# Will this change to a Trainium2 kernel pass its check?

The kernel runs 3 model parts in a row (loftr, wavlm, wan) on the 8 cores of one Trainium2 chip. It is written with Tile and Bass and kept as a source tree under src/, which a build step joins into one file. The check builds it, runs it in the instruction-level simulator with the race detector on, and compares the outputs with a reference. The source before the change passes.

## The change

~~~diff
--- a/src/common/exchange.py
+++ b/src/common/exchange.py
@@ -5,8 +5,8 @@
         incs = [cc.remote_dma_broadcast_einops(dst, src, remote_sem=got, **how) for got, (dst, src) in zip(cc.sems, pairs)]
         for got, inc, (dst, _) in zip(cc.sems, incs, pairs):
             cc.wait_inc(got, inc, acquire=[dst])
-def gather(tc, *pairs, pattern=GATHER):
-    _sends(tc, pairs, repeat=pattern)
+def gather(tc, *pairs, pattern=GATHER, stream=None):
+    _sends(tc, pairs, stream=stream, repeat=pattern)
 def scatter(tc, *pairs, pattern=SCATTER):
     _sends(tc, pairs, rearrange=pattern)
 def quiet_gather(tc, dst, src, pattern, after):
--- a/src/common/norms.py
+++ b/src/common/norms.py
@@ -3,7 +3,7 @@
 ACT = mybir.ActivationFunctionType
 def over_tiles(ap, kt):
     return ap.unsqueeze(1).to_broadcast([ap.shape[0], kt, ap.shape[-1]])
-def center_and_scale(h, *, x, xb, ready, ones, banks, c, sq, rs, out, kt, n, eps):
+def center_and_scale(h, *, x, xb, ready, ones, banks, c, sq, rs, out, kt, n, eps, fill=lambda n: None, gaps=(3, 5)):
     nc, pe, act, dve = h.nc, h.pe, h.act, h.dve
     d = float(kt * 128)
     b0, b1 = (b[:, 0:n] for b in banks)
@@ -11,6 +11,7 @@
         ready(k)
         ins = nc.tensor.matmul(b0, lhsT=ones, rhs=xb[:, k, :], start=k == 0, stop=k == kt - 1)
     summed = pe.up(ins)
+    fill(gaps[0])
     dve.wait(pe, summed)
     centred = dve.up(nc.vector.scalar_tensor_tensor(c, over_tiles(b0, kt), -1.0 / d, x, ALU.mult, ALU.add))
     act.wait(dve, centred)
@@ -19,6 +20,7 @@
     for k in range(kt):
         ins = nc.tensor.matmul(b1, lhsT=ones, rhs=sq[:, k, :], start=k == 0, stop=k == kt - 1)
     act.wait(pe, pe.up(ins))
+    fill(gaps[1])
     scale = rsqrt(h, rs, b1, 1.0 / d, eps)
     dve.wait(act, scale)
     return dve.up(nc.vector.tensor_tensor(out, c, over_tiles(rs, kt), ALU.mult))
--- a/src/common/warm.py
+++ b/src/common/warm.py
@@ -3,4 +3,9 @@
     for _ in range(count):
         ins = h.nc.tensor.matmul(bank[:, :], lhsT=k["ident"][:, :], rhs=rhs, start=True, stop=True)
     return h.pe.up(ins)
+def filler(h, k, bank):
+    def fill(count):
+        if count:
+            warm(h, k, bank, count)
+    return fill
 
--- a/src/loftr/attend.py
+++ b/src/loftr/attend.py
@@ -1,20 +1,21 @@
 from concourse import mybir
-from src.loftr.config import HEADS, KT, N, NA, PAIRS
+from src.loftr.config import KT, N, NA
 ALU, ACT = mybir.AluOpType, mybir.ActivationFunctionType
 BF16 = mybir.dt.bfloat16
-def inside(h, k, t, q):
+def inside(h, k, t):
     nc, pe, dve = h.nc, h.pe, h.dve
-    pe.wait(dve, q)
     mask = k["causal"][:, :].unsqueeze(1).to_broadcast([N, 6, N])
     for part in range(2):
         bank = h.bank[4 + part]
-        for i in range(3):
-            p = part * 3 + i
-            ins = nc.tensor.matmul(
-                bank[0:N, i * 160 : (i + 1) * 160], lhsT=t["l_kT"][:, p, :], rhs=t["l_qbd"][:, p, :, :], start=True, stop=True
-            )
+        for i in range(6):
+            head = part * 6 + i
+            for name, cols in (("l_qa", slice(0, NA)), ("l_qb", slice(NA, N))):
+                ins = nc.tensor.matmul(
+                    bank[0:N, i * N + cols.start : i * N + cols.stop], lhsT=t["l_kT"][:, head // 2, :], rhs=t[name][:, head, cols],
+                    start=True, stop=True,
+                )
         dve.wait(pe, pe.up(ins))
-        out = t["l_sm"][:, part * 6 : part * 6 + 6, :]
+        out = t["l_sm"][:, part * 6 : part * 6 + 6, 0:N]
         have = dve.up(nc.vector.tensor_tensor(out, bank[0:N, 0:480].rearrange("p (a n) -> p a n", n=N), mask, ALU.mult))
     return have
 def before(h, k, t):
@@ -33,17 +34,11 @@
         bank = h.bank[2 + part]
         for i in range(6):
             head = part * 6 + i
-            pair, hh = divmod(head, 2)
             out = bank[:, i * 65 : (i + 1) * 65]
-            nc.tensor.matmul(out[0:N], lhsT=t["l_sm"][:, head, :], rhs=t["l_v1"][:, head, :], start=True, stop=False, skip_group_check=True)
-            nc.tensor.matmul(
-                out[0:NA], lhsT=t["l_qbd"][:, pair, hh, 0:NA], rhs=t["l_pab"][:, pair * 65 : pair * 65 + 65],
-                start=False, stop=False, skip_group_check=True,
-            )
-            ins = nc.tensor.matmul(
-                out[NA:N], lhsT=t["l_qbd"][:, pair, hh, NA:N], rhs=t["l_pab"][:, 390 + pair * 65 : 390 + pair * 65 + 65],
-                start=False, stop=True, skip_group_check=True,
-            )
+            pab = t["l_pab"][:, :].rearrange("p (b k e) -> p b k e", b=2, e=65)
+            nc.tensor.matmul(out, lhsT=t["l_sm"][:, head, :], rhs=t["l_v1"][:, head, :], start=True, stop=False)
+            nc.tensor.matmul(out, lhsT=t["l_qa"][:, head, :], rhs=pab[:, 0, head // 2, :], start=False, stop=False)
+            ins = nc.tensor.matmul(out, lhsT=t["l_qb"][:, head, :], rhs=pab[:, 1, head // 2, :], start=False, stop=True)
         dve.wait(pe, pe.up(ins))
         src = bank[0:N, 0:390].rearrange("p (a e) -> p a e", e=65)
         den = t["l_rs"][0:N, part * 6 : part * 6 + 6]
--- a/src/loftr/close.py
+++ b/src/loftr/close.py
@@ -1,5 +1,6 @@
 from concourse import mybir
 from src.common import matmul, norms
+from src.common.warm import filler
 from src.loftr.config import B_M, EPS, G_M, KT, N
 ALU, ACT = mybir.AluOpType, mybir.ActivationFunctionType
 BF16 = mybir.dt.bfloat16
@@ -12,12 +13,13 @@
     x1 = dve.up(nc.vector.tensor_tensor(t["l_x1"][:, :, :], h.bank[5][:, 0:480].rearrange("p (k n) -> p k n", n=N), t["l_xT"][:, :, :], ALU.add))
     act.wait(dve, x1)
     return x1, act.up(nc.scalar.copy(t["l_x1b"][:, :, :], t["l_x1"][:, :, :]))
-def second_norm(h, k, t, x1b):
+def second_norm(h, k, t, x1b, between):
     norms.center_and_scale(
         h, x=t["l_x1"][:, :, :], xb=t["l_x1b"], ready=lambda i: i or h.pe.wait(h.act, x1b), ones=k["ones"][:, :],
         banks=(h.bank[1], h.bank[2]), c=t["l_c"][:, :, :], sq=t["l_sq"][:, :, :], rs=t["l_rs"][:, :],
-        out=t["l_n"][:, :, :], kt=KT, n=N, eps=EPS,
+        out=t["l_n"][:, :, :], kt=KT, n=N, eps=EPS, fill=filler(h, k, h.bank[3]), gaps=(3, 0),
     )
+    between()
     return norms.gain_and_bias(h, x=t["l_n"], out=t["l_h"], gain=k["vecs"][:, G_M : G_M + KT], bias=k["vecs"][:, B_M : B_M + KT], kt=KT)
 def feed_forward(h, k, t, have):
     nc, pe, act, dve = h.nc, h.pe, h.act, h.dve
--- a/src/loftr/front.py
+++ b/src/loftr/front.py
@@ -55,10 +55,9 @@
     act.wait(dve, low)
     up = act.up(nc.scalar.activation(e[:, :], e[:, :], ACT.Exp))
     dve.wait(act, up)
-    for rows, out in outs:
-        shape = dict(n=N)
-        z = bank[rows, 0:480].rearrange("p (k n) -> p k n", **shape)
-        x = e[rows, :].rearrange("p (k n) -> p k n", **shape)
+    for rows, out, cols in outs:
+        z = bank[rows, 0:480].rearrange("p (k n) -> p k n", n=N)[:, :, cols]
+        x = e[rows, :].rearrange("p (k n) -> p k n", n=N)[:, :, cols]
         ins = nc.vector.scalar_tensor_tensor(out, z, 1.0, x, ALU.add, ALU.max)
     return dve.up(ins)
 def _weights(h, s, name):
@@ -75,7 +74,7 @@
     matmul.bias_cols(nc, h.bank[3][:, 0:480], t["l_bias"][0:6, 1, :], k["pick80"], 6, N)
     keys = pe.up(matmul.weight_cols(nc, h.bank[3], t["l_wk"], hT, range(KT), 6, N, wait=_weights(h, s, "k")))
     vals = pe.up(matmul.token_rows(nc, h.bank[4:6], hT, t["l_wv"], t["l_bv"], k["ones"], KT, N, 384, wait=_weights(h, s, "v")))
-    kT = feature_map(h, h.bank[3], keys, t["l_e1"], [(slice(0, 128), t["l_kT"][:, :, :])])
+    kT = feature_map(h, h.bank[3], keys, t["l_e1"], [(slice(0, 128), t["l_kT"][:, :, :], slice(0, N))])
     act.wait(pe, vals)
     for part in range(2):
         src = h.bank[4 + part][0:N, 0:384].rearrange("p (a b) -> p a b", b=64)
@@ -85,10 +84,12 @@
     nc, pe = h.nc, h.pe
     matmul.bias_cols(nc, h.bank[6][:, 0:480], t["l_bias"][0:6, 0, :], k["pick80"], 6, N)
     qs = pe.up(matmul.weight_cols(nc, h.bank[6], t["l_wq"], t["l_h"], range(KT), 6, N))
-    return feature_map(
-        h, h.bank[6], qs, t["l_e2"],
-        [(slice(0, 64), t["l_qbd"][0:64, :, 0, :]), (slice(64, 128), t["l_qbd"][64:128, :, 1, :])],
-    )
+    outs = []
+    for half in range(2):
+        rows = slice(half * 64, half * 64 + 64)
+        for name, cols in (("l_qa", slice(0, NA)), ("l_qb", slice(NA, N))):
+            outs.append((rows, t[name][rows, half : 12 : 2, cols], cols))
+    return feature_map(h, h.bank[6], qs, t["l_e2"], outs)
 def states(h, k, t, kT, v1):
     nc, pe, act, dve = h.nc, h.pe, h.act, h.dve
     pe.wait(dve, kT)
--- a/src/loftr/layer.py
+++ b/src/loftr/layer.py
@@ -2,12 +2,15 @@
 from src.common.warm import warm
 from src.common.lanes import GELU, LN_EXP
 from src.loftr import attend, close, front
+from src.wan import crosskv
 def _names(t, *names):
     return [t["l_" + n] for n in names]
 def opening(h, s, k, t, ins):
     nc = h.nc
     with h.section("loftr_front", [*s.ring, s.small, s.rows]):
-        nc.gpsimd.memset(t["l_qbd"][:, :, :, :], 0.0)
+        nc.gpsimd.memset(t["l_qa"][:, :, :], 0.0)
+        nc.gpsimd.memset(t["l_qb"][:, :, :], 0.0)
+        nc.gpsimd.memset(t["l_sm"][:, :, 80:128], 0.0)
         zeroed = h.pool.up(nc.gpsimd.memset(t["l_v1"][:, :, :], 1.0))
         front.loads(h, s, k, t, ins)
         h.table(LN_EXP)
@@ -33,30 +36,38 @@
         h.dve.holds(*_names(t, "xT", "c", "sq", "rs", "n", "h", "kT", "e1", "v1", "send"), *used)
         h.dve.holds(*(k[n] for n in ("ident", "ones", "vecs")))
         h.act.holds(*_names(t, "c", "sq", "e1", "v1", "knat", "send", "n", "h"), k["vecs"], *used)
-        h.pool.holds(t["l_qbd"], *(k[n] for n in ("flip", "swap", "causal", "pick80", "pick64", "earlier", "every", "percore", "cols", "table", "eye")))
+        h.pool.holds(*_names(t, "qa", "qb", "sm"), *(k[n] for n in ("flip", "swap", "causal", "pick80", "pick64", "earlier", "every", "percore", "cols", "table", "eye")))
+def queries(h, k, t):
+    with h.section("loftr_queries"):
+        front.queries(h, k, t)
+        warm(h, k, h.bank[3], 4)
+        h.pe.holds(*_names(t, "wq", "h", "bias"), k["ident"], k["pick80"], h.bank[6], h.bank[3])
+        h.act.holds(t["l_e2"])
+        h.dve.holds(*_names(t, "e2", "qa", "qb"), h.bank[6])
 def inside(h, k, t):
     with h.section("loftr_inside"):
-        attend.inside(h, k, t, front.queries(h, k, t))
-        vectors.turn(h, k["vecs"], t["l_vrows"], 12, 24, k["ident"], h.bank[7])
-        warm(h, k, h.bank[3], 4)
-        h.pe.holds(*_names(t, "kT", "qbd", "vrows", "wq", "h", "bias"), k["ident"], k["pick80"], *h.bank[3:8])
-        h.act.holds(t["l_e2"])
-        h.dve.holds(*_names(t, "sm", "e2", "qbd"), k["causal"], k["vecs"], *h.bank[4:8])
+        attend.inside(h, k, t)
+        vectors.turn(h, k["vecs"], t["l_vrows"], 12, 24, k["ident"], h.bank[6])
+        h.pe.holds(*_names(t, "kT", "qa", "qb", "vrows"), k["ident"], *h.bank[4:7])
+        h.dve.holds(t["l_sm"], k["causal"], k["vecs"], *h.bank[4:7])
 def prefix(h, k, t):
     with h.section("loftr_prefix"):
         attend.before(h, k, t)
-        warm(h, k, h.bank[7], 10)
-        h.pe.holds(t["l_got"], k["earlier"], k["every"], k["ident"], *h.bank[0:2], h.bank[7])
+        h.pe.holds(t["l_got"], k["earlier"], k["every"], *h.bank[0:2])
         h.act.holds(t["l_pre"], h.bank[0])
         h.dve.holds(t["l_pre"], h.bank[1])
-def closing(h, k, t):
+def closing(h, k, t, n):
     with h.section("loftr_close"):
+        counts = []
+        banks = [h.bank[3], h.bank[4]]
         mixed = attend.mix(h, k, t)
         x1, x1b = close.project(h, k, t, mixed)
-        have = close.second_norm(h, k, t, x1b)
+        have = close.second_norm(h, k, t, x1b, lambda: counts.extend(crosskv.project(h, k, n, banks)))
         h.table(GELU)
+        crosskv.store(h, n, banks, counts)
+        h.pe.holds(n["n_memT"], n["n_wckv"], n["n_bckv"], at=counts[1])
         y = close.feed_forward(h, k, t, have)
-        h.pe.holds(*_names(t, "sm", "v1", "qbd", "pab", "mix", "mixT", "x1b", "sq", "h", "hid", "wo", "wup", "wdown", "bias"), *h.bank)
+        h.pe.holds(*_names(t, "sm", "v1", "qa", "qb", "pab", "mix", "mixT", "x1b", "sq", "h", "hid", "wo", "wup", "wdown", "bias"), *h.bank)
         h.pe.holds(*(k[n] for n in ("ident", "ones", "pick80")))
         h.dve.holds(*_names(t, "rs", "mix", "x1", "xT", "c", "sq", "n", "h", "y"), k["vecs"], *h.bank)
         h.act.holds(*_names(t, "mixT", "x1", "x1b", "c", "sq", "hid", "n", "h"), k["vecs"], *h.bank)
--- a/src/loftr/plan.py
+++ b/src/loftr/plan.py
@@ -19,14 +19,15 @@
     ("l_kT", [128, 6, 80], BF16, "AC", 9472),
     ("l_e1", [128, 480], F32, "AC", 10432),
     ("l_e2", [128, 480], F32, "AC", 12352),
-    ("l_qbd", [128, 6, 2, 80], BF16, "AC", 14272),
+    ("l_qa", [128, 12, 128], BF16, "WM", 0),
+    ("l_qb", [128, 12, 128], BF16, "WM", 3072),
     ("l_v1", [80, 12, 65], BF16, "AC", 16192),
     ("l_knat", [80, 768], BF16, "AC", 17760),
     ("l_send", [128, 780], BF16, "AC", 19296),
     ("l_got", [128, 780], BF16, "AC", 26496),
     ("l_pre", [128, 780], BF16, "AC", 28064),
     ("l_pab", [128, 780], BF16, "AC", 29632),
-    ("l_sm", [80, 12, 80], BF16, "AC", 33344),
+    ("l_sm", [80, 12, 128], BF16, "WM", 6144),
     ("l_x1", [128, 6, 80], F32, "AC", 36864),
     ("l_mix", [80, 768], BF16, "AC", 10432),
     ("l_mixT", [128, 6, 80], BF16, "AC", 12352),
--- a/src/schedule.py
+++ b/src/schedule.py
@@ -37,23 +37,24 @@
         loftr_front.later_loads(s, l, ins, ("o",))
     wavlm.zeros(h, k, w)
     exchange.scatter(tc, (l["l_got"][:, :], l["l_send"][:, :]), pattern=exchange.ROWS)
-    loftr.inside(h, k, l)
-    wan.mem_columns(h, k, n)
+    loftr.queries(h, k, l)
     with h.section("small_wavlm", [s.late]):
         wavlm_loads.small_loads(h, s.late, nc.scalar, k, w, ins)
     loftr.prefix(h, k, l)
     exchange.scatter(tc, (l["l_pab"][:, :], l["l_pre"][:, :]), pattern=exchange.ROWS)
-    wan.cross_project(h, k, n)
+    loftr.inside(h, k, l)
+    wan.mem_columns(h, k, n)
     with h.section("small_wan", [s.late]):
         wan_loads.vector_rows(h, s.late, nc.scalar, k["rows2"], ins)
     with s.block(h, "stream_wavlm", gate=l["l_pab"]):
         loftr_front.later_loads(s, l, ins, ("mup", "mdown"))
-        wavlm_loads.loads(s, w, ins)
-        wan_loads.slot_columns(h, s, n, ins)
+        wavlm_loads.loads(s, w, ins, ("k", "v", "q"))
+    loftr.closing(h, k, l, n)
+    with s.block(h, "stream_wavlm_o"):
+        wavlm_loads.loads(s, w, ins, ("o",))
     exchange.quiet_gather(
         tc, n["n_kv2g"][:, :, :, :, :].rearrange("p t a r c -> p (t a) r c"), flat(n["n_kvs2"], "p t a c -> p (t a) c"),
         "R p j c -> S p j R c", l["l_pab"][:, :])
-    loftr.closing(h, k, l)
     wavlm.vector_table(h, k, w)
     wan.cond(h, k, n)
     wavlm.project(h, s, k, w, l["l_y"], l["l_y"][:, :, 0:NA])
@@ -69,39 +70,41 @@
         wan_loads.late_small(h, s.late, nc.sync, n, ins)
     exchange.gather(tc, *((flat(w[f"w_xg{c}"]), flat3(w[f"w_nb{c}"])) for c in range(2)))
     wan.modulation(h, k, n)
-    exchange.gather(tc, (n["n_modg"][:, :].rearrange("p (r c) -> p r c", r=8), n["n_msend"][:, :]))
+    exchange.gather(tc, (n["n_modg"][:, :].rearrange("p (r c) -> p r c", r=8), n["n_msend"][:, :]), stream="mod")
     exchange.quiet_gather(tc, y0_all[:, :, :], l["l_ynat"][:, :], "R p f -> S R p f", w["w_xg1"][:, :, :, :])
-    with s.block(h, "stream_cross", gate=w["w_xg1"]):
-        wan_loads.square(s, n, ins, "cq", range(0, 3))
+    with s.block(h, "stream_slots", gate=w["w_xg1"]):
+        wan_loads.slot_columns(h, s, n, ins)
+        wan_loads.square(s, n, ins, "cq", range(0, 1))
     wavlm.feed_forward(h, k, w)
     exchange.scatter(tc, *((flat(w[f"w_parts{c}"]), flat(w[f"w_part{c}"])) for c in range(2)))
     wan.spread(h, k, n)
     wan.fold(h, n, range(0, 6))
     wan.keep_warm(h, k, 8)
     with s.block(h, "stream_o", gate=w["w_parts1"]):
-        wan_loads.square(s, n, ins, "o", range(0, 3))
+        wan_loads.square(s, n, ins, "cq", range(1, 3))
     wavlm.finish(h, k, w)
     wan.input_norm(h, k, n, w)
     exchange.gather(tc, (flat(n["n_ng"]), flat3(n["n_wn"])))
     wan.rope_tables(h, k, n)
     with s.block(h, "stream_cq", gate=n["n_ng"]):
         wan_loads.square(s, n, ins, "cq", range(3, 4))
-        wan_loads.square(s, n, ins, "o", range(3, 4))
-        wan_loads.square(s, n, ins, "co", range(0, 1))
+        wan_loads.square(s, n, ins, "o", range(0, 1))
     wan.keep_warm(h, k, 8)
     wan.queries_keys(h, k, n)
     exchange.gather(tc, (n["n_sg"][:, :], n["n_srow"][:, :]), pattern="R p f -> S (R p) f")
     wan.values_rope(h, k, n)
     wan.keep_warm(h, k, 6, bank=5)
     with s.block(h, "stream_co", gate=n["n_sg"]):
-        wan_loads.square(s, n, ins, "co", range(1, 4))
+        wan_loads.square(s, n, ins, "o", range(1, 4))
+        wan_loads.square(s, n, ins, "co", range(0, 2))
     wan.self_attention(h, k, n)
     exchange.scatter(tc, (flat(n["n_recv"]), flat(n["n_send"])))
     wan.keep_warm(h, k, 10)
     wan.zeros(h, n)
     wavlm.rows_out(h, k, w)
     wan.token_stages(h, k, n, w)
-    with s.block(h, "stream_ffn"):
+    with s.block(h, "stream_ffn", gate=n["n_recv"]):
+        wan_loads.square(s, n, ins, "co", range(2, 4))
         wan_loads.feed_forward(s, n, ins)
     exchange.gather(tc, *((flat(n[f"n_hg{c}"]), flat3(n[f"n_h3{c}"])) for c in range(4)))
     exchange.quiet_gather(tc, y1_all[:, :, :], w["w_ynat"][:, :], "R p f -> S R p f", n["n_hg3"][:, :, :, :])
--- a/src/wan/crosskv.py
+++ b/src/wan/crosskv.py
@@ -19,16 +19,21 @@
         have = lane.up(copy(t["n_memT"][:, b * 4 : b * 4 + 4, :], view.rearrange("p (k r) -> p k r", r=256)))
         pe.wait(lane, have)
 def project(h, k, t, banks):
-    nc, pe, act, dve = h.nc, h.pe, h.act, h.dve
+    nc, pe = h.nc, h.pe
+    counts = []
     for tt, bank in enumerate(banks):
         out = bank[:, 0:384]
         nc.tensor.matmul(out, lhsT=k["ones"][0:1, :], rhs=t["n_bckv"][0:1, :], start=True, stop=False)
         for kk in range(12):
             ins = nc.tensor.matmul(out, lhsT=t["n_memT"][:, kk, tt * 128 : tt * 128 + 128], rhs=t["n_wckv"][:, kk, :], start=False, stop=kk == 11)
-        done = pe.up(ins)
+        counts.append(pe.up(ins))
+    return counts
+def store(h, t, banks, counts):
+    nc, act, dve = h.nc, h.act, h.dve
+    for tt, bank in enumerate(banks):
         lane, copy = (act, nc.scalar.copy) if tt else (dve, nc.vector.tensor_copy)
-        lane.wait(pe, done)
-        lane.up(copy(t["n_kvs2"][:, tt, :, :], out.rearrange("p (a c) -> p a c", a=2)))
+        lane.wait(h.pe, counts[tt])
+        lane.holds(t["n_kvs2"], at=lane.up(copy(t["n_kvs2"][:, tt, :, :], bank[:, 0:384].rearrange("p (a c) -> p a c", a=2))))
 def keys(h, k, t, banks):
     nc, pe, act, dve = h.nc, h.pe, h.act, h.dve
     vecs = k["vecs2"]
--- a/src/wan/layer.py
+++ b/src/wan/layer.py
@@ -26,12 +26,6 @@
         h.pe.holds(*_names(t, "mem", "memT"), k["ident"], *h.bank[0:3])
         h.act.holds(t["n_memT"], h.bank[1])
         h.dve.holds(t["n_memT"], h.bank[0], h.bank[2])
-def cross_project(h, k, t):
-    with h.section("wan_cross_project"):
-        crosskv.project(h, k, t, h.bank[3:5])
-        h.pe.holds(*_names(t, "memT", "wckv", "bckv"), k["ones"], *h.bank[3:5])
-        h.act.holds(t["n_kvs2"], h.bank[4])
-        h.dve.holds(t["n_kvs2"], h.bank[3])
 def cross_keys(h, k, t):
     with h.section("wan_keys"):
         crosskv.keys(h, k, t, h.bank[0:3])
--- a/src/wan/tokens.py
+++ b/src/wan/tokens.py
@@ -1,6 +1,7 @@
 import math
 from concourse import mybir
 from src.common import attend, matmul, norms
+from src.common.warm import filler
 from src.wan.config import D, EPS, GATE1, KT, N, SCALE, SCALE2, SHIFT2
 ALU, ACT = mybir.AluOpType, mybir.ActivationFunctionType
 def tiles(bank, n=N):
@@ -107,7 +108,7 @@
     norms.center_and_scale(
         h, x=t["n_x3"][:, :, :], xb=t["n_x3b"], ready=lambda i: i % 6 or h.pe.wait(h.act, x3b[i // 6]), ones=k["ones"][:, :],
         banks=(h.bank[6], h.bank[7]), c=t["n_c"][:, :, :], sq=t["n_sq"][:, :, :], rs=t["n_rs"][:, :],
-        out=t["n_n"][:, :, :], kt=KT, n=N, eps=EPS,
+        out=t["n_n"][:, :, :], kt=KT, n=N, eps=EPS, fill=filler(h, k, h.bank[5]), gaps=(5, 8),
     )
     return norms.gain_and_bias(
         h, x=t["n_n"], out=None, gain=t["n_mods"][:, SCALE2 : SCALE2 + 12], bias=t["n_mods"][:, SHIFT2 : SHIFT2 + 12], kt=KT,
--- a/src/wavlm/close.py
+++ b/src/wavlm/close.py
@@ -1,5 +1,6 @@
 from concourse import mybir
 from src.common import ffn, matmul, norms
+from src.common.warm import filler
 from src.wavlm.config import B_A, B_M, EPS, G_A, G_M, KT, N
 ALU = mybir.AluOpType
 BF16 = mybir.dt.bfloat16
@@ -7,7 +8,7 @@
     norms.center_and_scale(
         h, x=t[x][:, :, :], xb=t[xb], ready=lambda i: i or h.pe.wait(h.act, count), ones=k["ones"][:, :],
         banks=(h.bank[6], h.bank[7]), c=t["w_c"][:, :, :], sq=t["w_sq"][:, :, :], rs=t["w_rs"][:, :],
-        out=t["w_c"][:, :, :], kt=KT, n=N, eps=EPS,
+        out=t["w_c"][:, :, :], kt=KT, n=N, eps=EPS, fill=filler(h, k, h.bank[2]),
     )
     return norms.gain_and_bias(h, x=t["w_c"], out=t[out], gain=k["vecs2"][:, gain : gain + KT], bias=k["vecs2"][:, bias : bias + KT], kt=KT)
 def project(h, k, t, x):
--- a/src/wavlm/qkv.py
+++ b/src/wavlm/qkv.py
@@ -3,8 +3,8 @@
 from src.common.stream import weight_view
 from src.wavlm.config import KT, N
 ALU, ACT = mybir.AluOpType, mybir.ActivationFunctionType
-def loads(s, t, ins):
-    for name in ("k", "v", "q", "o"):
+def loads(s, t, ins, names):
+    for name in names:
         s.halves(("w", name), t["w_w" + name], ins["wavlm_w_" + name], parts=1)
 def ffn_loads(s, t, ins):
     for name in ("up", "down"):
~~~

## Review

The diff places the new l_qa and l_qb, and l_sm, in area WM at offsets 0, 3072 and 6144 in src/loftr/plan.py. Which other tiles are placed in WM, at which offsets, and where are the area and its size declared?

~~~text
$ grep -rnE '"WM"|WM\b' src
src/wan/plan.py:13:    ("n_wckv", [128, 12, 384], BF16, "WM", 18432),
src/wan/plan.py:20:    ("n_kv2g", [128, 2, 2, 8, 192], BF16, "WM", 0),
src/wan/plan.py:21:    ("n_k2T", [128, 12, 256], BF16, "WM", 12288),
src/wan/plan.py:37:    ("n_cs", [128, 2, 768], BF16, "WM", 24576),
src/wan/plan.py:46:    ("n_pT", [128, 4, 768], BF16, "WM", 18432),
src/wan/plan.py:68:    ("n_hid", [112, 5, 512], BF16, "WM", 18432),
src/wan/plan.py:71:    ("n_yall", [128, 8, 768], BF16, "WM", 0),
src/common/arena.py:3:SIZES = dict(W1=73728, W2=46080, WM=27648, WF=9216, CK=16384, AC=38912)
~~~

WM also holds n_kv2g at 0, n_k2T at 12288 and n_wckv at 18432, so n_kv2g, [128, 2, 2, 8, 192] in BF16 or 12288 bytes, covers the new l_qa, l_qb and l_sm. Its first writer is the quiet_gather of the diff's src/schedule.py hunk. How does src/common/exchange.py order a remote arrival against the receiver's earlier readers?

~~~text
$ cat -n src/common/exchange.py | sed -n '1,50p'
1	ALL = [list(range(8))]
2	GATHER, SCATTER, ROWS = "R p f -> S p R f", "R p S f -> S p R f", "R (S p) f -> S (R p) f"
3	def _sends(tc, pairs, stream=None, **how):
4	    with tc.collective(replica_groups=ALL, shared_outs=[dst for dst, _ in pairs], sems=len(pairs), stream=stream) as cc:
5	        incs = [cc.remote_dma_broadcast_einops(dst, src, remote_sem=got, **how) for got, (dst, src) in zip(cc.sems, pairs)]
6	        for got, inc, (dst, _) in zip(cc.sems, incs, pairs):
7	            cc.wait_inc(got, inc, acquire=[dst])
8	def gather(tc, *pairs, pattern=GATHER):
9	    _sends(tc, pairs, repeat=pattern)
10	def scatter(tc, *pairs, pattern=SCATTER):
11	    _sends(tc, pairs, rearrange=pattern)
12	def quiet_gather(tc, dst, src, pattern, after):
13	    pool = tc.nc.gpsimd
14	    gate = pool.keepalive_nop([pool.lower_ap(after)])
15	    with tc.issue_after(gate.ins):
16	        _sends(tc, [(dst, src)], stream="quiet", repeat=pattern)
~~~

src/common/exchange.py shows quiet_gather sending on stream "quiet" behind a keepalive_nop on l_pab, and each send declares shared_outs. The diff also adds stream="mod". Where in lib/concourse are collective, shared_outs and stream defined?

~~~text
$ grep -rnE 'shared_outs|issue_after|def collective|def wait_inc|stream: *(str|Optional)|streams?\[' lib/concourse
(library or docs, not printed)
~~~

The grep, cut at 40 of 74 lines, pointed among other places to lib/concourse/tile.py at 671, 692 and 727, the last of them wait_inc. Nothing yet says whether the exchange waits for receivers. What do the lines around 665 to 740 of that file say about shared_outs, entry ordering and stream?

~~~text
$ cat -n lib/concourse/tile.py | sed -n '664,742p'
(library or docs, not printed)
~~~

The lines read in lib/concourse/tile.py mention an entry barrier; they name no dependency of the signals on shared_outs, nor stream, so both stay open. The diff lengthens n_memT's life into loftr.closing and loads slot_columns later. Which addresses do the src/wan/plan.py tiles near n_wckv and n_kv2g take?

~~~text
$ cat -n src/wan/plan.py | sed -n '4,76p'
4	    *((f"n_wo{q}", [128, 3, 1536], BF16, "W1", 9216 * q) for q in range(4)),
5	    *((f"n_wcq{q}", [128, 3, 1536], BF16, "W1", 36864 + 9216 * q) for q in range(4)),
6	    *((f"n_wco{q}", [128, 3, 1536], BF16, "W2", 9216 * q) for q in range(4)),
7	    ("n_wup", [128, 12, 560], BF16, "W1", 0),
8	    ("n_wdown", [112, 5, 1536], BF16, "W1", 13440),
9	    *((f"n_hg{c}", [128, 8, 3, 64], BF16, "W1", 36864 + 3072 * c) for c in range(4)),
10	    *((f"n_part{c}", [128, 8, 3, 64], BF16, "W1", 49152 + 3072 * c) for c in range(4)),
11	    *((f"n_parts{c}", [128, 8, 3, 64], BF16, "W1", 61440 + 3072 * c) for c in range(4)),
12	    ("n_raw", [128, 12, 3, 256], BF16, "W1", 0),
13	    ("n_wckv", [128, 12, 384], BF16, "WM", 18432),
14	    ("n_wf", [128, 6, 6, 128], BF16, "WF", 0),
15	    ("n_mem", [128, 2, 1536], BF16, "W2", 36864),
16	    ("n_memT", [128, 12, 256], BF16, "W2", 27648),
17	    ("n_junk", [128, 1536], BF16, "W1", 66048),
18	    ("n_junk32", [128, 2, 3, 128], F32, "W2", 30720),
19	    ("n_kvs2", [128, 2, 2, 192], BF16, "AC", 31232),
20	    ("n_kv2g", [128, 2, 2, 8, 192], BF16, "WM", 0),
21	    ("n_k2T", [128, 12, 256], BF16, "WM", 12288),
22	    ("n_modg", [128, 72], F32, "CK", 15456),
23	    ("n_mods", [128, 72], F32, "CK", 15744),
24	    ("n_sc", [128, 12], BF16, "CK", 16032),
25	    ("n_mod0", [128, 12], BF16, "CK", 16064),
26	    ("n_bslot", [128, 8], F32, "CK", 16096),
27	    ("n_btmp", [128, 6], F32, "CK", 16320),
28	    ("n_msend", [128, 9], F32, "CK", 16160),
29	    ("n_gg", [128, 12], F32, "CK", 16224),
30	    ("n_r2", [128, 2], F32, "CK", 16288),
31	    ("n_bias", [12, 4, 128], BF16, "CK", 7264),
32	    ("n_bckv", [1, 384], BF16, "CK", 5152),
33	    ("n_wn", [128, 6, 64], BF16, "AC", 29888),
34	    ("n_ng", [128, 8, 6, 64], BF16, "W2", 18432),
35	    ("n_csn", [128, 12, 64], BF16, "W1", 64512),
36	    ("n_dup", [128, 12, 128], BF16, "W2", 24576),
37	    ("n_cs", [128, 2, 768], BF16, "WM", 24576),
38	    ("n_kq", [128, 1792], BF16, "AC", 0),
39	    ("n_rot", [128, 1792], BF16, "AC", 3584),
40	    ("n_sqr", [128, 2, 512], BF16, "AC", 7168),
41	    ("n_t1", [128, 2, 512], BF16, "AC", 9216),
42	    ("n_t2", [128, 2, 512], BF16, "AC", 33472),
43	    ("n_rk", [128, 512], F32, "AC", 11264),
44	    ("n_p", [128, 3, 512], BF16, "AC", 13312),
45	    ("n_v", [128, 4, 256], BF16, "AC", 16384),
46	    ("n_pT", [128, 4, 768], BF16, "WM", 18432),
47	    ("n_srow", [1, 1024], BF16, "AC", 25280),
48	    ("n_sg", [8, 1024], BF16, "AC", 31424),
49	    ("n_neg", [128, 6], F32, "AC", 23296),
50	    ("n_tot", [128, 6], F32, "AC", 23328),
51	    ("n_rq", [128, 6], F32, "AC", 23360),
52	    ("n_send", [128, 8, 2, 64], BF16, "AC", 18432),
53	    ("n_recv", [128, 8, 2, 64], BF16, "AC", 20480),
54	    ("n_mixB", [128, 4, 64], BF16, "AC", 22784),
55	    ("n_x2", [128, 12, 64], F32, "W2", 36864),
56	    ("n_x2b", [128, 12, 64], BF16, "W2", 39936),
57	    ("n_x3", [128, 12, 64], F32, "W2", 41472),
58	    ("n_x3b", [128, 12, 64], BF16, "W2", 44544),
59	    ("n_q2p", [128, 6, 4, 64], BF16, "AC", 0),
60	    ("n_p2", [128, 6, 256], BF16, "AC", 3072),
61	    ("n_pT2", [128, 12, 128], BF16, "AC", 6144),
62	    ("n_cmix", [128, 12, 64], BF16, "AC", 9216),
63	    ("n_c", [128, 12, 64], F32, "AC", 10752),
64	    ("n_sq", [128, 12, 64], BF16, "AC", 13824),
65	    ("n_n", [128, 12, 64], BF16, "AC", 15360),
66	    *((f"n_h3{c}", [128, 3, 64], BF16, "AC", 16896 + 384 * c) for c in range(4)),
67	    ("n_rs", [128, 64], F32, "AC", 22528),
68	    ("n_hid", [112, 5, 512], BF16, "WM", 18432),
69	    ("n_y", [128, 12, 64], BF16, "AC", 0),
70	    ("n_ynat", [128, 768], BF16, "AC", 3072),
71	    ("n_yall", [128, 8, 768], BF16, "WM", 0),
72	]
~~~

n_memT fills W2 27648 to 33792, n_kvs2 lies at AC 31232, n_wco2 and n_wco3 at W2 18432 to 36864, n_raw at W1 0. The schedule hunk now loads co 2 and 3 after wan.token_stages in trace order, and the src/wan/tokens.py hunk adds a filler on bank 5. Which sections and banks do src/wan/layer.py's token stages hold, and where is co read?

~~~text
$ cat -n src/wan/layer.py | sed -n '16,95p'
16	        mod.columns(h, k, t, h.bank[7])
17	        h.pe.holds(*_names(t, "wmod", "sc"), h.bank[7])
18	        h.dve.holds(t["n_msend"], k["vecs2"], h.bank[7])
19	def keep_warm(h, k, count, bank=7):
20	    with h.section("warm"):
21	        warm(h, k, h.bank[bank], count)
22	        h.pe.holds(k["ident"], h.bank[bank])
23	def mem_columns(h, k, t):
24	    with h.section("wan_mem"):
25	        crosskv.turn_mem(h, k, t, h.bank[0:3])
26	        h.pe.holds(*_names(t, "mem", "memT"), k["ident"], *h.bank[0:3])
27	        h.act.holds(t["n_memT"], h.bank[1])
28	        h.dve.holds(t["n_memT"], h.bank[0], h.bank[2])
29	def cross_project(h, k, t):
30	    with h.section("wan_cross_project"):
31	        crosskv.project(h, k, t, h.bank[3:5])
32	        h.pe.holds(*_names(t, "memT", "wckv", "bckv"), k["ones"], *h.bank[3:5])
33	        h.act.holds(t["n_kvs2"], h.bank[4])
34	        h.dve.holds(t["n_kvs2"], h.bank[3])
35	def cross_keys(h, k, t):
36	    with h.section("wan_keys"):
37	        crosskv.keys(h, k, t, h.bank[0:3])
38	        h.pe.holds(t["n_kv2g"], k["ident"], *h.bank[0:3])
39	        h.act.holds(*_names(t, "kv2g", "junk", "r2", "gg", "k2T"), *h.bank[0:3])
40	        h.dve.holds(*_names(t, "kv2g", "gg", "r2", "k2T"), k["vecs2"], *h.bank[0:3])
41	def spread(h, k, t):
42	    with h.section("wan_spread"):
43	        mod.slot_bias(h, k, t, h.bank[5], mod.spread(h, t))
44	        h.pe.holds(*_names(t, "raw", "mod0"), h.bank[5])
45	        h.dve.holds(*_names(t, "mod0", "modg", "mods", "bslot", "btmp"), k["vecs2"], k["percore"], h.bank[5])
46	def fold(h, t, rows):
47	    with h.section("wan_fold"):
48	        mod.fold(h, t, rows)
49	        h.act.holds(*_names(t, "raw", "mods", "junk32"))
50	        h.dve.holds(*_names(t, "raw", "mods", "wf", "junk32"))
51	def rope_tables(h, k, t):
52	    with h.section("wan_tables"):
53	        rope.tables(h, k, t, h.bank[4:6])
54	        h.pe.holds(t["n_dup"], k["ident"], *h.bank[4:6])
55	        h.act.holds(t["n_cs"], h.bank[5])
56	        h.dve.holds(*_names(t, "csn", "dup", "cs"), h.bank[4])
57	def input_norm(h, k, t, w):
58	    with h.section("wan_input"):
59	        close.input_norm(h, k, t, w, lambda i: None)
60	        h.pe.holds(w["w_y"], w["w_sq"], k["ones"], *h.bank[6:8])
61	        h.act.holds(w["w_c"], w["w_sq"], w["w_rs"], h.bank[7])
62	        h.dve.holds(w["w_y"], w["w_c"], w["w_rs"], t["n_wn"], *h.bank[6:8])
63	def queries_keys(h, k, t):
64	    with h.section("wan_qk"):
65	        qkv.project(h, k, t)
66	        h.pe.holds(*_names(t, "ng", "wf", "sqr"), k["cols"], *h.bank[0:6])
67	        h.act.holds(*_names(t, "sqr", "bslot"), *h.bank[0:6])
68	        h.dve.holds(*_names(t, "kq", "bslot"), k["vecs2"], *h.bank[0:6])
69	def values_rope(h, k, t):
70	    with h.section("wan_rope"):
71	        done = []
72	        for i, slot in enumerate((KA, KB, QA, QB)):
73	            done.append(rope.rotate(
74	                h, k, t, at=qkv.AT[slot], n=qkv.WIDTH[slot], bank=h.bank[i], buffer=i % 2, free=done[i - 2] if i > 1 else 0,
75	                table=512 if slot == QB else 0))
76	        qkv.values(h, t)
77	        h.pe.holds(*_names(t, "ng", "wf", "kq"), k["swap"], *h.bank[0:4], *h.bank[6:8])
78	        h.act.holds(t["n_v"], *h.bank[6:8])
79	        h.pool.holds(*_names(t, "kq", "cs", "t1"))
80	        h.dve.holds(*_names(t, "v", "cs", "t1", "t2", "rot"), *h.bank[0:4], *h.bank[6:8])
81	def self_attention(h, k, t):
82	    with h.section("wan_selfatt"):
83	        keys, rq = selfatt.scales(h, k, t)
84	        selfatt.attention(h, k, t, keys, rq)
85	        h.pe.holds(*_names(t, "sg", "rot", "p", "v", "pT"), k["ones"], k["ident"], *h.bank)
86	        h.act.holds(*_names(t, "rk", "rq", "p", "neg", "tot", "pT", "send", "bslot"), *h.bank)
87	        h.dve.holds(*_names(t, "rk", "rq", "rot", "p", "neg", "tot", "pT", "send", "bslot"), k["percore"], *h.bank)
88	def zeros(h, t):
89	    with h.section("wan_zeros"):
90	        h.pool.up(h.nc.gpsimd.memset(t["n_q2p"][:, :, 1:3, :], 0.0))
91	        h.pool.holds(t["n_q2p"])
92	def token_stages(h, k, t, w):
93	    with h.section("wan_tokens"):
94	        x2b = tokens.output(h, k, t, w["w_y"][:, :, :])
95	        q = tokens.queries(h, k, t, x2b)
~~~

src/wan/layer.py 92 to 95 show one section for token stages but not yet where co is read. Sections there list engine holds per tile. n_memT, n_wckv and n_bckv (CK 5152, 768 bytes) must now survive stream_wavlm and small_wan. Which tiles outside src/wan/plan.py's n_ names are placed in W1, W2, CK or AC from 30000?

~~~text
$ grep -rnE '"([a-mo-z]_?)[a-z0-9_{}]*", \[.*"(W1|W2|WM|WF|CK|AC", 3)' src
src/wavlm/plan.py:3:    ("w_wk", [128, 6, 768], BF16, "W2", 0),
src/wavlm/plan.py:4:    ("w_wv", [128, 6, 768], BF16, "W2", 9216),
src/wavlm/plan.py:5:    ("w_wq", [128, 6, 768], BF16, "W2", 18432),
src/wavlm/plan.py:6:    ("w_wo", [128, 6, 768], BF16, "W2", 27648),
src/wavlm/plan.py:7:    ("w_wup", [128, 6, 384], BF16, "W2", 36864),
src/wavlm/plan.py:8:    ("w_wdown", [128, 3, 768], BF16, "W2", 41472),
src/wavlm/plan.py:9:    ("w_bias", [6, 5, 128], BF16, "CK", 10336),
src/wavlm/plan.py:10:    ("w_bv", [1, 768], BF16, "CK", 11616),
src/wavlm/plan.py:12:    ("w_vs", [64, 768], BF16, "CK", 13920),
src/wavlm/plan.py:13:    ("w_pos", [128, 6, 256], BF16, "WF", 0),
src/wavlm/plan.py:14:    ("w_qbd", [128, 6, 2, 64], BF16, "WF", 3072),
src/wavlm/plan.py:15:    ("w_vn", [128, 2, 768], BF16, "WF", 4608),
src/wavlm/plan.py:27:    ("w_c", [128, 6, 64], F32, "AC", 31424),
src/wavlm/plan.py:28:    ("w_n", [128, 6, 64], F32, "AC", 32960),
src/wavlm/plan.py:29:    *((f"w_nb{c}", [128, 3, 64], BF16, "AC", 34496 + 384 * c) for c in range(2)),
src/wavlm/plan.py:30:    ("w_hid", [128, 3, 512], BF16, "AC", 35264),
src/wavlm/plan.py:31:    *((f"w_xg{c}", [128, 8, 3, 64], BF16, "W2", 3072 * c) for c in range(2)),
src/wavlm/plan.py:32:    *((f"w_part{c}", [128, 8, 3, 64], BF16, "W2", 6144 + 3072 * c) for c in range(2)),
src/wavlm/plan.py:33:    *((f"w_parts{c}", [128, 8, 3, 64], BF16, "W2", 12288 + 3072 * c) for c in range(2)),
src/common/consts.py:9:    ("ident", [128, 128], BF16, "CK", 0),
src/common/consts.py:10:    ("flip", [128, 128], BF16, "CK", 256),
src/common/consts.py:11:    ("swap", [128, 128], BF16, "CK", 512),
src/common/consts.py:12:    ("ones", [128, 128], BF16, "CK", 768),
src/common/consts.py:13:    ("causal", [80, 80], BF16, "CK", 1024),
src/common/consts.py:14:    ("pick80", [12, 12, 80], BF16, "CK", 1184),
src/common/consts.py:15:    ("pick64", [12, 12, 64], BF16, "CK", 3104),
src/common/consts.py:16:    ("earlier", [128, 128], BF16, "CK", 4640),
src/common/consts.py:17:    ("every", [128, 128], BF16, "CK", 4896),
src/common/consts.py:18:    ("percore", [128, PER_CORE], F32, "CK", 6688),
src/common/consts.py:19:    ("cols", [128, 4], BF16, "CK", 16128),
src/common/consts.py:20:    ("vecs", [128, 24], F32, "CK", 6752),
src/common/consts.py:21:    ("vecs2", [128, 104], F32, "CK", 6848),
src/common/consts.py:22:    ("rows2", [128, 128], BF16, "WF", 7680),
src/loftr/plan.py:3:    ("l_wk", [128, 6, 768], BF16, "W1", 0),
src/loftr/plan.py:4:    ("l_wv", [128, 6, 768], BF16, "W1", 9216),
src/loftr/plan.py:5:    ("l_wq", [128, 6, 768], BF16, "W1", 18432),
src/loftr/plan.py:6:    ("l_wo", [128, 6, 768], BF16, "W1", 27648),
src/loftr/plan.py:7:    ("l_wup", [128, 6, 1536], BF16, "W1", 36864),
src/loftr/plan.py:8:    ("l_wdown", [128, 12, 768], BF16, "W1", 55296),
src/loftr/plan.py:9:    ("l_bias", [12, 5, 128], BF16, "CK", 7264),
(44 lines in all)
~~~

The list, cut at 40 of 44 lines, puts w_wk, w_wv and w_wq at W2 0 to 27648, clear of n_memT, and w_wo on it at 27648, now loaded after closing; rows2 lies in WF, clear of n_bckv. The tokens hunk fills bank 5 and co 2 and 3 load late. Which banks and co weights does src/wan/tokens.py use before its norm?

~~~text
$ cat -n src/wan/tokens.py | sed -n '38,117p'
38	        counts.append(act.up(nc.scalar.copy(t["n_x2b"][:, 6 * b : 6 * b + 6, :], t["n_x2"][:, 6 * b : 6 * b + 6, :])))
39	    return counts
40	def queries(h, k, t, x2b):
41	    nc, pe, act, dve = h.nc, h.pe, h.act, h.dve
42	    banks = h.bank[5:7]
43	    done = matmul.square(
44	        h, banks=banks, w=quarters(t, "cq"), x=t["n_x2b"], bias=t["n_bias"][:, 1, :], pick=k["pick64"],
45	        ready=halves(lambda c: pe.wait(act, c), x2b))
46	    pe.holds(*(t[f"n_wcq{q}"] for q in range(4)), at=done[1])
47	    total = h.bank[7][:, 0:N]
48	    for b, bank in enumerate(banks):
49	        act.wait(pe, done[b])
50	        sq = act.up(nc.scalar.activation(t["n_sq"][:, 6 * b : 6 * b + 6, :], tiles(bank), ACT.Square))
51	        pe.wait(act, sq)
52	        for i in range(6):
53	            kk = 6 * b + i
54	            ins = nc.tensor.matmul(total, lhsT=k["ones"][:, :], rhs=t["n_sq"][:, kk, :], start=kk == 0, stop=kk == KT - 1)
55	    act.wait(pe, pe.up(ins))
56	    scale = norms.rsqrt(h, t["n_rs"][:, :], total, 1.0 / D, EPS, factor=math.log(SCALE))
57	    dve.wait(act, scale)
58	    rs = t["n_rs"][:, :].unsqueeze(1).unsqueeze(1).to_broadcast([128, 3, 2, N])
59	    for b, bank in enumerate(banks):
60	        out = t["n_q2p"][:, 3 * b : 3 * b + 3, 0:4:3, :]
61	        ins = nc.vector.tensor_tensor(out, bank[:, 0:384].rearrange("p (a e n) -> p a e n", e=2, n=N), rs, ALU.mult)
62	    return dve.up(ins)
63	def cross(h, k, t, q):
64	    have = []
65	    nc, pe, act, dve = h.nc, h.pe, h.act, h.dve
66	    pe.wait(dve, q)
67	    def score(pair, out):
68	        for hh in range(2):
69	            ins = nc.tensor.matmul(
70	                out, lhsT=t["n_q2p"][:, pair, 2 * hh : 2 * hh + 2, :], rhs=t["n_k2T"][:, 2 * pair + hh, :],
71	                start=hh == 0, stop=hh == 1, skip_group_check=True,
72	            )
73	        return ins
74	    done = attend.weights(
75	        h, k, score=score, banks=h.bank[0:3], p=t["n_p2"], pT=t["n_pT2"], neg=t["n_neg"], total=t["n_tot"], turn_banks=h.bank[3:5]
76	    )
77	    for part in range(2):
78	        bank = h.bank[part]
79	        pe.wait(*done[part])
80	        for i in range(6):
81	            head = part * 6 + i
82	            for rt in range(2):
83	                v = t["n_kv2g"][:, rt, 1, :, :].rearrange("p r c -> p (r c)")
84	                ins = nc.tensor.matmul(
85	                    bank[:, i * N : i * N + N], lhsT=v[:, head * 128 : head * 128 + 128],
86	                    rhs=t["n_pT2"][:, (head // 2) * 2 + rt, (head % 2) * N : (head % 2) * N + N], start=rt == 0, stop=rt == 1,
87	                )
88	        mixed = pe.up(ins)
89	        lane, copy = (act, nc.scalar.copy) if part else (dve, nc.vector.tensor_copy)
90	        lane.wait(pe, mixed)
91	        have.append((lane, lane.up(copy(t["n_cmix"][:, part * 6 : part * 6 + 6, :], tiles(bank)))))
92	    return have
93	def cross_output(h, k, t, cmix):
94	    nc, pe, act, dve = h.nc, h.pe, h.act, h.dve
95	    done = matmul.square(
96	        h, banks=h.bank[2:4], w=quarters(t, "co"), x=t["n_cmix"], bias=t["n_bias"][:, 2, :], pick=k["pick64"],
97	        ready=halves(lambda c: pe.wait(*c), cmix))
98	    x3b = []
99	    for b in range(2):
100	        cols = slice(6 * b, 6 * b + 6)
101	        dve.wait(pe, done[b])
102	        x3 = dve.up(nc.vector.tensor_tensor(t["n_x3"][:, cols, :], tiles(h.bank[2 + b]), t["n_x2"][:, cols, :], ALU.add))
103	        act.wait(dve, x3)
104	        x3b.append(act.up(nc.scalar.copy(t["n_x3b"][:, cols, :], t["n_x3"][:, cols, :])))
105	    return x3b
106	def second_norm(h, k, t, x3b):
107	    norms.center_and_scale(
108	        h, x=t["n_x3"][:, :, :], xb=t["n_x3b"], ready=lambda i: i % 6 or h.pe.wait(h.act, x3b[i // 6]), ones=k["ones"][:, :],
109	        banks=(h.bank[6], h.bank[7]), c=t["n_c"][:, :, :], sq=t["n_sq"][:, :, :], rs=t["n_rs"][:, :],
110	        out=t["n_n"][:, :, :], kt=KT, n=N, eps=EPS,
111	    )
112	    return norms.gain_and_bias(
113	        h, x=t["n_n"], out=None, gain=t["n_mods"][:, SCALE2 : SCALE2 + 12], bias=t["n_mods"][:, SHIFT2 : SHIFT2 + 12], kt=KT,
114	        chunks=[t[f"n_h3{c}"] for c in range(4)])
~~~

src/wan/tokens.py 93 to 97 answer: cross_output multiplies by the co quarters. Before it, queries uses banks 5, 6 and 7; after it, second_norm passes a ready that waits for the first x3b count at tile 0 and for the second at tile 6. Those lines do not show which section calls cross_output. Does src/wan/layer.py call it inside token_stages, so ahead of stream_ffn in trace order, and which banks does PE hold there?

~~~text
$ cat -n src/wan/layer.py | sed -n '92,135p'
92	def token_stages(h, k, t, w):
93	    with h.section("wan_tokens"):
94	        x2b = tokens.output(h, k, t, w["w_y"][:, :, :])
95	        q = tokens.queries(h, k, t, x2b)
96	        cmix = tokens.cross(h, k, t, q)
97	        x3b = tokens.cross_output(h, k, t, cmix)
98	        tokens.second_norm(h, k, t, x3b)
99	        h.table(GELU)
100	        h.pe.holds(*_names(t, "mixB", "bias", "x2b", "sq", "q2p", "k2T", "p2", "pT2", "kv2g", "cmix", "wco0", "wco1", "wco2", "wco3", "x3b"))
101	        h.pe.holds(k["pick64"], k["ones"], k["ident"], *h.bank)
102	        h.act.holds(*_names(t, "x2", "x2b", "sq", "rs", "p2", "neg", "tot", "pT2", "cmix", "x3", "x3b", "c", "n", "mods"), *h.bank)
103	        h.dve.holds(*_names(t, "mixB", "x2", "mods", "q2p", "rs", "neg", "tot", "p2", "pT2", "cmix", "x3", "c", "n"), w["w_y"], *h.bank)
104	def feed_forward(h, k, t):
105	    with h.section("wan_ffn"):
106	        bias = k["vecs2"][:, B_UP : B_UP + 5]
107	        x = _names(t, *(f"hg{c}" for c in range(4)))
108	        have = ffn.up(h, x=x, w=t["n_wup"], bias=bias, hid=t["n_hid"], tiles=UP_TILES, rows=UP_ROWS, banks=h.bank)
109	        part = _names(t, *(f"part{c}" for c in range(4)))
110	        ffn.down(h, hid=t["n_hid"], w=t["n_wdown"], part=part, tiles=UP_TILES, rows=UP_ROWS, banks=h.bank, have=have, reuse=UP_TILES)
111	        h.pe.holds(*x, *_names(t, "wup", "wdown", "hid"), *h.bank)
112	        h.act.holds(t["n_hid"], k["vecs2"], *h.bank)
113	        h.dve.holds(*h.bank)
114	def finish(h, k, t):
115	    with h.section("wan_finish"):
116	        close.finish(h, k, t)
117	        h.pe.holds(*_names(t, "parts0", "parts1", "parts2", "parts3", "bias", "y"), k["pick64"], k["ident"], *h.bank[0:3])
118	        h.act.holds(*_names(t, "x2", "y", "ynat"), *h.bank[0:3])
119	        h.dve.holds(*_names(t, "x2", "x3", "mods"), *h.bank[0:3])
~~~

src/wan/layer.py 97 and 100 answer: wan_tokens calls cross_output and PE holds wco0 to wco3 and all banks at 101, so co 2 and 3 are read ahead, in trace order, of the loads the diff puts in stream_ffn. What does src/common/arena.py, which set the area sizes, do with a tile read before its load?

~~~text
$ cat -n src/common/arena.py | sed -n '1,70p'
1	from concourse import mybir
2	BF16, F32 = mybir.dt.bfloat16, mybir.dt.float32
3	SIZES = dict(W1=73728, W2=46080, WM=27648, WF=9216, CK=16384, AC=38912)
4	def region_starts():
5	    at, out = 0, {}
6	    for name, size in SIZES.items():
7	        out[name] = at
8	        at += size
9	    return out, at
10	STARTS, TOTAL = region_starts()
11	class Arena:
12	    def __init__(self, nc):
13	        self.nc = nc
14	        self.base = -(-nc.sbuf_base // 32) * 32
15	        self.fence = nc.alloc_sbuf_tensor("arena", [128, TOTAL], mybir.dt.uint8, align_bytes=32)
16	        self.placed = {}
17	    def place(self, name, shape, dtype, region, offset=0):
18	        size = mybir.dt.size(dtype)
19	        for n in shape[1:]:
20	            size *= n
21	        assert offset % 32 == 0 and offset + size <= SIZES[region], (name, offset, size, region)
22	        t = self.nc.alloc_sbuf_tensor_at(name, list(shape), dtype, offset=self.base + STARTS[region] + offset)
23	        self.placed[name] = t
24	        return t
25	    def plan(self, rows):
26	        return {name: self.place(name, shape, dtype, region, offset) for name, shape, dtype, region, offset in rows}
~~~

src/common/arena.py fixes every planned tile at an address and holds no slot, and those lines show no read check, so the late co loads remain the heaviest risk. The diff's closing stores banks 3 and 4 after the norm, before feed_forward. Which banks does src/loftr/close.py's feed_forward write, and on which counts does PE wait first?

~~~text
$ cat -n src/loftr/close.py | sed -n '1,56p'
1	from concourse import mybir
2	from src.common import matmul, norms
3	from src.loftr.config import B_M, EPS, G_M, KT, N
4	ALU, ACT = mybir.AluOpType, mybir.ActivationFunctionType
5	BF16 = mybir.dt.bfloat16
6	def project(h, k, t, mixed):
7	    nc, pe, act, dve = h.nc, h.pe, h.act, h.dve
8	    matmul.bias_cols(nc, h.bank[5][:, 0:480], t["l_bias"][0:6, 2, :], k["pick80"], 6, N)
9	    pe.wait(act, mixed)
10	    done = pe.up(matmul.weight_cols(nc, h.bank[5], t["l_wo"], t["l_mixT"], range(KT), 6, N))
11	    dve.wait(pe, done)
12	    x1 = dve.up(nc.vector.tensor_tensor(t["l_x1"][:, :, :], h.bank[5][:, 0:480].rearrange("p (k n) -> p k n", n=N), t["l_xT"][:, :, :], ALU.add))
13	    act.wait(dve, x1)
14	    return x1, act.up(nc.scalar.copy(t["l_x1b"][:, :, :], t["l_x1"][:, :, :]))
15	def second_norm(h, k, t, x1b):
16	    norms.center_and_scale(
17	        h, x=t["l_x1"][:, :, :], xb=t["l_x1b"], ready=lambda i: i or h.pe.wait(h.act, x1b), ones=k["ones"][:, :],
18	        banks=(h.bank[1], h.bank[2]), c=t["l_c"][:, :, :], sq=t["l_sq"][:, :, :], rs=t["l_rs"][:, :],
19	        out=t["l_n"][:, :, :], kt=KT, n=N, eps=EPS,
20	    )
21	    return norms.gain_and_bias(h, x=t["l_n"], out=t["l_h"], gain=k["vecs"][:, G_M : G_M + KT], bias=k["vecs"][:, B_M : B_M + KT], kt=KT)
22	def feed_forward(h, k, t, have):
23	    nc, pe, act, dve = h.nc, h.pe, h.act, h.dve
24	    for lane, count in have:
25	        pe.wait(lane, count)
26	    hid = []
27	    for part in range(2):
28	        bank = h.bank[6 + part]
29	        matmul.bias_cols(nc, bank[:, 0:480], t["l_bias"][0:12, 4, :], k["pick80"], 6, N, first=part * 6)
30	        done = pe.up(matmul.weight_cols(nc, bank, t["l_wup"], t["l_h"], range(KT), 6, N, first=part * 6))
31	        act.wait(pe, done)
32	        hid.append(act.up(nc.scalar.activation(
33	            t["l_hid"][:, part * 6 : part * 6 + 6, :], bank[:, 0:480].rearrange("p (k n) -> p k n", n=N), ACT.Gelu_apprx_tanh)))
34	    matmul.bias_cols(nc, h.bank[0][:, 0:480], t["l_bias"][0:6, 3, :], k["pick80"], 6, N)
35	    for part in range(2):
36	        pe.wait(act, hid[part])
37	        ins = matmul.weight_cols(nc, h.bank[0], t["l_wdown"], t["l_hid"], range(6 * part, 6 * part + 6), 6, N, last=part == 1)
38	    done = pe.up(ins)
39	    dve.wait(pe, done)
40	    return dve.up(nc.vector.tensor_tensor(
41	        t["l_y"][:, :, :], h.bank[0][:, 0:480].rearrange("p (k n) -> p k n", n=N), t["l_x1"][:, :, :], ALU.add))
42	def token_major(h, k, t):
43	    nc, pe, act = h.nc, h.pe, h.act
44	    view = h.bank[1][0:N, 0:384].bitcast(BF16)
45	    for i in range(KT):
46	        ins = nc.tensor.transpose(view[:, i * 128 : (i + 1) * 128], t["l_y"][:, i, :], k["ident"][:, :])
47	    act.wait(pe, pe.up(ins))
48	    return act.up(nc.scalar.copy(t["l_ynat"][:, :], view))
~~~

src/loftr/close.py 24 to 41 answer: feed_forward writes banks 6, 7 and 0 after waiting on the norm's counts, so banks 3 and 4 are not overwritten there. The co loads decide. In src/common/stream.py, which the diff's wavlm/qkv.py imports, how does a block's load follow its gate and earlier readers, and does anything hold readers back for a later load?

~~~text
$ cat -n src/common/stream.py | sed -n '1,80p'
1	from contextlib import contextmanager
2	from src.common.lanes import Lane
3	RING = 12
4	class Stream:
5	    def __init__(self, tc):
6	        self.tc = tc
7	        self.ring = [Lane(tc, tc.nc.sync, f"ring{i}") for i in range(RING)]
8	        self.turn = 0
9	        self.at = {}
10	    @contextmanager
11	    def block(self, h, name, gate=None, small=None):
12	        with h.section(name, [*self.ring, *([small] if small else [])]):
13	            if gate is not None:
14	                sp = self.tc.nc.sync
15	                h.sp.up(sp.keepalive_nop([sp.lower_ap(gate[:])]))
16	                h.sp.holds(gate)
17	            yield
18	    def load(self, dst, src, holds, engine=None):
19	        lane = self.ring[self.turn % RING]
20	        self.turn += 1
21	        engine = engine or self.tc.nc.sync
22	        if lane.n:
23	            engine.wait_ge(lane.sem, lane.n)
24	        lane.up(engine.dma_start(out=dst, in_=src), 16)
25	        lane.holds(holds, at=lane.n)
26	        return lane, lane.n
27	    def halves(self, key, dst, w, parts=2):
28	        src = weight_view(w)
29	        kt = src.shape[1]
30	        for i in range(parts):
31	            rows = slice(i * kt // parts, (i + 1) * kt // parts)
32	            self.at[(*key, i)] = self.load(dst[:, rows, :], src[:, rows, :], dst)
33	def weight_view(w):
34	    return w.rearrange("(k p) n -> p k n", p=128)
~~~

src/common/stream.py answers: load states a wait for its ring lane when that lane's count lane.n is set, inside a section that starts with the gate if one is given, and registers the tile on that lane; those lines show nothing that makes an earlier section wait for a later load. How Tile orders sections was not read. Does the changed kernel read n_wco2 and n_wco3 before they are loaded?

## Verdict

1. The diff moves the loads of co 2 and 3 from stream_co, ahead of wan.self_attention, to stream_ffn, after wan.token_stages.
2. src/wan/layer.py:97 calls cross_output inside wan_tokens; src/wan/tokens.py:95-97 multiplies by the co quarters and is passed waits on cmix alone. PE holds wco2 and wco3 at layer.py:100. Before, the load stood earlier in the trace and Tile likely ordered PE behind it. Now the load follows, and src/common/stream.py:10-26 makes no earlier section wait; Tile likely orders the load behind the read.
3. src/wan/plan.py:6 puts these tiles at W2 18432 to 36864, where n_ng (18432), n_dup (24576) and n_junk32 (30720) also lie, with w_wq and w_wo (src/wavlm/plan.py:5-6). PE likely finds other tensors' bytes: this weighs most and should fire.
4. n_memT (W2 27648 to 33792) is clear of w_wk, w_wv and w_wq, which end at 27648; w_wo now loads after closing.
5. Banks 3 and 4 in closing: feed_forward (src/loftr/close.py:27-41) writes 6, 7 and 0, so it does not overwrite them.
6. Bank 5 filler: PE holds h.bank (layer.py:101), and tokens.py:108 waits for x3b.
7. Open: n_kv2g over l_qa, l_qb and l_sm in WM against peers' sends (an entry barrier exists, its dependencies unread), stream "mod", the wavlm filler on bank 2, and n_raw's readers beyond spread and fold.

Forecast: bad read.

## The check

~~~text
tile_stack_loftr_wavlm_wan.py: 37 modules, 1889 lines
E   concourse.bass_interp.WorkerFailure: Worker process crashed during simulation: 1 (exit code 1), 2 (exit code 1), 3 (exit code 1), 4 (exit code 1), 5 (exit code 1), 6 (exit code 1), 7 (exit code 1), 8 (exit code 1)
E   Worker 1 raised RuntimeError: Attempt to read data for sbuf tensor timed_kernel/n_wco2_195 (id: 108) accessed memory that's potentially conflicting with
E     - timed_kernel/n_ng_233 (debug: Some(OpDebugInfo(OpDebugInfoData { op_name: None, tensorizer_id: None, filename: Some("tile_stack_loftr_wavlm_wan.py"), lineno: Some(25), bass_funcname: Some("common_arena__Arena.place"), kernel_name: Some("test_tile_stack_loftr_wavlm_wan:timed_kernel"), 
E    [len(self.mem_ids) = 186]
E   caused by RuntimeError: in instruction I-2851: OpDebugInfo(OpDebugInfoData { op_name: None, tensorizer_id: None, filename: Some("tile_stack_loftr_wavlm_wan.py"), lineno: Some(222), bass_funcname: Some("common_matmul__weight_cols"), kernel_name: Some("test_tile_stack_loftr_wavlm_wan:timed_kernel"), 
E   (The other workers' errors are in this exception's `raised`, and on stderr.)
1 failed
~~~

## Finding the cause

The check failed with a read of n_wco2_195 that found n_ng_233 bytes, in common_matmul's weight_cols, which answers the forecast's question for n_wco2 and does not name n_wco3. The diff's src/schedule.py hunk places that load. Where exactly do stream_co, the n_recv scatter, wan.token_stages and stream_ffn stand in the changed src/schedule.py?

~~~text
$ cat -n src/schedule.py | sed -n '66,125p'
66	    with s.block(h, "stream_mod", gate=w["w_vg"], small=s.late):
67	        wan_loads.mod_columns(s, n, ins, 0)
68	        wan_loads.mod_columns(s, n, ins, 1)
69	        wavlm_loads.ffn_loads(s, w, ins)
70	        wan_loads.late_small(h, s.late, nc.sync, n, ins)
71	    exchange.gather(tc, *((flat(w[f"w_xg{c}"]), flat3(w[f"w_nb{c}"])) for c in range(2)))
72	    wan.modulation(h, k, n)
73	    exchange.gather(tc, (n["n_modg"][:, :].rearrange("p (r c) -> p r c", r=8), n["n_msend"][:, :]), stream="mod")
74	    exchange.quiet_gather(tc, y0_all[:, :, :], l["l_ynat"][:, :], "R p f -> S R p f", w["w_xg1"][:, :, :, :])
75	    with s.block(h, "stream_slots", gate=w["w_xg1"]):
76	        wan_loads.slot_columns(h, s, n, ins)
77	        wan_loads.square(s, n, ins, "cq", range(0, 1))
78	    wavlm.feed_forward(h, k, w)
79	    exchange.scatter(tc, *((flat(w[f"w_parts{c}"]), flat(w[f"w_part{c}"])) for c in range(2)))
80	    wan.spread(h, k, n)
81	    wan.fold(h, n, range(0, 6))
82	    wan.keep_warm(h, k, 8)
83	    with s.block(h, "stream_o", gate=w["w_parts1"]):
84	        wan_loads.square(s, n, ins, "cq", range(1, 3))
85	    wavlm.finish(h, k, w)
86	    wan.input_norm(h, k, n, w)
87	    exchange.gather(tc, (flat(n["n_ng"]), flat3(n["n_wn"])))
88	    wan.rope_tables(h, k, n)
89	    with s.block(h, "stream_cq", gate=n["n_ng"]):
90	        wan_loads.square(s, n, ins, "cq", range(3, 4))
91	        wan_loads.square(s, n, ins, "o", range(0, 1))
92	    wan.keep_warm(h, k, 8)
93	    wan.queries_keys(h, k, n)
94	    exchange.gather(tc, (n["n_sg"][:, :], n["n_srow"][:, :]), pattern="R p f -> S (R p) f")
95	    wan.values_rope(h, k, n)
96	    wan.keep_warm(h, k, 6, bank=5)
97	    with s.block(h, "stream_co", gate=n["n_sg"]):
98	        wan_loads.square(s, n, ins, "o", range(1, 4))
99	        wan_loads.square(s, n, ins, "co", range(0, 2))
100	    wan.self_attention(h, k, n)
101	    exchange.scatter(tc, (flat(n["n_recv"]), flat(n["n_send"])))
102	    wan.keep_warm(h, k, 10)
103	    wan.zeros(h, n)
104	    wavlm.rows_out(h, k, w)
105	    wan.token_stages(h, k, n, w)
106	    with s.block(h, "stream_ffn", gate=n["n_recv"]):
107	        wan_loads.square(s, n, ins, "co", range(2, 4))
108	        wan_loads.feed_forward(s, n, ins)
109	    exchange.gather(tc, *((flat(n[f"n_hg{c}"]), flat3(n[f"n_h3{c}"])) for c in range(4)))
110	    exchange.quiet_gather(tc, y1_all[:, :, :], w["w_ynat"][:, :], "R p f -> S R p f", n["n_hg3"][:, :, :, :])
111	    wan.keep_warm(h, k, 10)
112	    wan.feed_forward(h, k, n)
113	    exchange.scatter(tc, *((flat(n[f"n_parts{c}"]), flat(n[f"n_part{c}"])) for c in range(4)))
114	    y0 = outs[0]
115	    nc.scalar.dma_start(out=y0[0:512, :].rearrange("(r p) f -> r p f", p=NA), in_=y0_all[:, 0:NA, :])
116	    nc.scalar.dma_start(out=y0[512:640, :].rearrange("(r p) f -> r p f", p=NB), in_=y0_all[:, NA:, :])
117	    nc.scalar.dma_start(out=outs[1][:, :].rearrange("(r p) f -> r p f", p=NA), in_=y1_all[:, :, :])
118	    wan.finish(h, k, n)
119	    exchange.gather(tc, (n["n_yall"][:, :, :], n["n_ynat"][:, :]))
120	    for half in range(2):
121	        dst = outs[2][:, half * 768 : half * 768 + 768].rearrange("(r p) f -> p r f", p=NA)
122	        (nc.sync, nc.scalar)[half].dma_start(out=dst, in_=n["n_yall"][half * 64 : half * 64 + 64, :, :])
~~~

Lines 105 to 108 of src/schedule.py answer: wan.token_stages precedes stream_ffn, which alone of lines 66 to 122 loads co 2 and 3; the n_recv scatter stands at 101. This patch gives those two loads their own block behind that scatter, with the same gate. Does the check then pass?

The message names a read of n_wco2 that met bytes of n_ng, in weight_cols. Both tiles start at W2 18432 (src/wan/plan.py:6 and 34). The n_ng gather at src/schedule.py:87 writes those bytes, and the changed line 107 loads co 2 and 3 inside stream_ffn, after wan.token_stages at line 105. That section calls cross_output (src/wan/layer.py:97), which multiplies by the co quarters (src/wan/tokens.py:95-97), so PE reads n_wco2 while its bytes are still those of n_ng. The change set this off by taking co 2 and 3 out of stream_co and putting them behind their reader. The patch places them after the scatter at line 101 and before line 105, and keeps the gate on n_recv, so the two loads still stand later in the trace than before the change.

~~~diff
--- a/src/schedule.py
+++ b/src/schedule.py
@@ -99,12 +99,13 @@
         wan_loads.square(s, n, ins, "co", range(0, 2))
     wan.self_attention(h, k, n)
     exchange.scatter(tc, (flat(n["n_recv"]), flat(n["n_send"])))
+    with s.block(h, "stream_co_late", gate=n["n_recv"]):
+        wan_loads.square(s, n, ins, "co", range(2, 4))
     wan.keep_warm(h, k, 10)
     wan.zeros(h, n)
     wavlm.rows_out(h, k, w)
     wan.token_stages(h, k, n, w)
     with s.block(h, "stream_ffn", gate=n["n_recv"]):
-        wan_loads.square(s, n, ins, "co", range(2, 4))
         wan_loads.feed_forward(s, n, ins)
     exchange.gather(tc, *((flat(n[f"n_hg{c}"]), flat3(n[f"n_h3{c}"])) for c in range(4)))
     exchange.quiet_gather(tc, y1_all[:, :, :], w["w_ynat"][:, :], "R p f -> S R p f", n["n_hg3"][:, :, :, :])
~~~

The read of n_wco2 likely finds its own bytes, since the load now precedes wan.token_stages in trace order, and the check likely passes. A failure elsewhere, such as the unread n_kv2g overlap in WM or the stream "mod", remains possible.

~~~text
tile_stack_loftr_wavlm_wan.py: 37 modules, 1890 lines
Relative error of output 0 in the simulator: 3.018e-03
Relative error of output 1 in the simulator: 8.437e-03
Relative error of output 2 in the simulator: 8.072e-03
1 passed
~~~

The fix was run again with one part left out at a time (lines of the changed kernel):
- src/schedule.py:102: needed; without it: E   concourse.bass_interp.WorkerFailure: Worker process crashed during simulation: 1 (exit code 1), 2 (exit code 1), 3 (exit code 1), 4 (exit code 1), 5 (exit code 1), 6 (exit code 1), 7 (exit code 1)
- src/schedule.py:107: not needed, the check passes without it.

What is left of the fix, which passes:

~~~diff
--- a/src/schedule.py
+++ b/src/schedule.py
@@ -99,6 +99,8 @@
         wan_loads.square(s, n, ins, "co", range(0, 2))
     wan.self_attention(h, k, n)
     exchange.scatter(tc, (flat(n["n_recv"]), flat(n["n_send"])))
+    with s.block(h, "stream_co_late", gate=n["n_recv"]):
+        wan_loads.square(s, n, ins, "co", range(2, 4))
     wan.keep_warm(h, k, 10)
     wan.zeros(h, n)
     wavlm.rows_out(h, k, w)
~~~

## Why

The change took the load of co 2 and 3 out of stream_co and put it in stream_ffn, which src/schedule.py traces after wan.token_stages. That section calls cross_output (src/wan/layer.py:97), which multiplies by the co quarters (src/wan/tokens.py:95-97), so n_wco2 was read ahead of its load. n_wco2 and n_ng both start at W2 18432 (src/wan/plan.py), and the check stopped at a read of n_wco2 potentially conflicting with n_ng; n_wco3 is not named. Adding stream_co_late ahead of wan.token_stages made the check pass, also with the load in stream_ffn kept. With that block left out workers crashed again, though the printed line names no tile. In these runs the check passed where src/schedule.py loaded co 2 and 3 ahead of wan.token_stages, and failed where it did not.

Read before the verdict: src/common/exchange.py:1-50, lib/concourse/tile.py:664-742, src/wan/plan.py:4-76, src/wan/layer.py:16-95, src/wan/tokens.py:38-117, src/wan/layer.py:92-135, src/common/arena.py:1-70, src/loftr/close.py:1-56, src/common/stream.py:1-80.
